# Will this change to a Trainium2 kernel pass its check?

The kernel runs 3 model parts in a row (bertl, mixerl, mpt1b) on the 8 cores of one Trainium2 chip. It is written with Tile and Bass and kept as a source tree under src/, which a build step joins into one file. The check builds it, runs it in the instruction-level simulator with the race detector on, and compares the outputs with a reference. The source before the change passes.

## The change

~~~diff
--- a/src/bertl/attention.py
+++ b/src/bertl/attention.py
@@ -54,7 +54,6 @@
         s.ends(s.pe.last(), *(a[n] for n in ("wq", "wk", "wv", "xT0", "xT1")))
         k.max_banks = (7, 0, 6, 1, 2, 3, 4, 5, 0, 1)
         run(scores.maxima(k, 1, 1, 4))
-        k.stream.open()
         names = [f"x{j}" for j in range(10)] + [f"p{i}" for i in range(4)]
         names += ["ident", "ones", "vecs0", "cols0", "bias", "q0", "q1", "k0", "k1", "v", "bv", "nm", "part", "neg", "ls", "rec"]
         leave(k, names)
--- a/src/common/norms.py
+++ b/src/common/norms.py
@@ -1,4 +1,4 @@
-from src.common.ctx import ALU
+from src.common.ctx import ACT, ALU
 def half_stats(k, ln, h, src, *after):
     s = k.s
     s.dve.wait(*after)
@@ -18,11 +18,15 @@
     return line.mark(line.eng.tensor_scalar(out=out, in0=src, scalar1=mean, scalar2=r, op0=ALU.subtract, op1=ALU.mult))
 def affine16(k, out, t, src, mean, r, gain, bias, m, p):
     s, v = k.s, k.nc.vector
-    s.dve.wait(m)
-    s.dve.wait(s.dve.mark(v.tensor_scalar(out=t[0], in0=src, scalar1=mean, scalar2=None, op0=ALU.subtract)))
-    s.dve.wait(s.dve.mark(v.tensor_tensor(out=t[1], in0=t[0], in1=gain, op=ALU.mult)), p)
+    s.act.wait(m)
+    for n in range(2):
+        c = slice(512 * n, 512 * n + 512)
+        d = s.act.mark(k.nc.scalar.activation(out=t[0][:, c], in_=src[:, c], func=ACT.Identity, scale=-1.0, bias=mean))
+        s.dve.wait(d)
+        g = s.dve.mark(v.tensor_tensor(out=t[1][:, c], in0=t[0][:, c], in1=gain[:, c], op=ALU.mult))
+    s.dve.wait(g, p)
     s.dve.wait(s.dve.mark(v.tensor_scalar(out=t[0], in0=t[1], scalar1=r, scalar2=None, op0=ALU.mult)))
-    return s.dve.mark(v.tensor_tensor(out=out, in0=t[0], in1=bias, op=ALU.add))
+    return s.dve.mark(v.tensor_tensor(out=out, in0=bias, in1=t[0], op=ALU.subtract))
 def affine(k, line, out, t, src, mean, r, gain, bias, m=None, p=None):
     line.wait(m)
     m = line.mark(line.eng.scalar_tensor_tensor(out=t, in0=src, scalar=mean, in1=gain, op0=ALU.subtract, op1=ALU.mult))
--- a/src/common/output.py
+++ b/src/common/output.py
@@ -2,8 +2,8 @@
 Q = 16
 def buffers(k):
     return [k.nc.dram_tensor(f"every{i}", list(o.shape), BF, addr_space="Shared") for i, o in enumerate(k.outs[:2])]
-def gather_rows(link, dst, src):
-    return link.gather(dst, src, "R (j q) c -> S (j R q) c", q=Q)
+def gather_rows(link, dst, src, group=None):
+    return link.gather(dst, src, "R (j q) c -> S (j R q) c", group=group, q=Q)
 def store(k, out, src, act=False):
     with k.tc.If((k.pid_both if act else k.pid) == 0):
         (k.nc.scalar if act else k.nc.sync).dma_start(out=out, in_=src)
--- a/src/common/stream.py
+++ b/src/common/stream.py
@@ -31,13 +31,11 @@
         rows = src[:, c0 : c0 + m].rearrange("(k p) m -> p k m", p=128)
         step = max(1, 1024 // m)
         return [(tensor, tensor[:, i : i + step, :], rows[:, i : i + step, :]) for i in range(0, kt, step)]
-    def _load(self, pieces, ring, gate=0):
+    def _load(self, pieces, ring, gate=False):
         k, sems, counts, done = self.k, self.rings[ring], [0] * ring, {}
         with self._section(done):
             if gate:
-                if gate > self.gates:
-                    self.open()
-                k.nc.sync.wait_ge(self.gate_sem, gate)
+                self._gate()
             for r, (tensor, out, src) in zip(self._next(ring, len(pieces)), pieces):
                 if counts[r]:
                     k.nc.sync.wait_ge(sems[r], counts[r])
@@ -46,18 +44,18 @@
                 done.setdefault((sems[r], counts[r]), []).append(tensor[:])
     def weight(self, tensor, src, c0=0):
         self._load(self._pieces(tensor, src, c0), HEAD)
-    def open(self):
+    def _gate(self):
         self.gates += 1
         self.k.nc.tensor.nop().then_inc(self.gate_sem, 1)
+        self.k.nc.sync.wait_ge(self.gate_sem, self.gates)
     def turn(self):
         with self._section({}):
-            self.open()
-            self.k.nc.sync.wait_ge(self.gate_sem, self.gates)
+            self._gate()
     def later(self, weights, order=(0,) * 4):
         pieces = [iter(self._pieces(*w)) for w in weights]
         self.waiting += [next(pieces[i]) for i in order]
-    def drip(self, n=1, opened=False):
+    def drip(self, n=1):
         if n and self.waiting:
-            self._load(self.waiting[:n], DRIP, self.gates + (not opened))
+            self._load(self.waiting[:n], DRIP, True)
             del self.waiting[:n]
 
--- a/src/schedule.py
+++ b/src/schedule.py
@@ -52,8 +52,8 @@
     k.stream.drip(drips)
 def send_part(k, link, dst, src, group=None):
     link.scatter(k.a[dst][:], k.a[src][:], "R (S q) n -> S (R q) n", group=group, S=8)
-def rows_out(k, link, i, first, last, src):
-    output.gather_rows(link, k.every[i][128 * first : 128 * last, :], src)
+def rows_out(k, link, i, first, last, src, group=None):
+    output.gather_rows(link, k.every[i][128 * first : 128 * last, :], src, group)
 def store_tiles(k, i, first, last):
     out, src = (t[128 * first : 128 * last, :].rearrange("(a e) c -> e a c", e=16) for t in (k.outs[i], k.every[i]))
     output.store(k, out, src)
@@ -66,7 +66,6 @@
         k.pid = k.nc.sync.partition_id()
         k.pid_both = k.nc.partition_id([EngineType.SP, EngineType.Activation])
         link.scatter(a["recvA"][:], a["mixA"][:], "R p S t -> S p R t")
-        k.stream.drip(4, opened=True)
         residual.start_a(k)
         outproj.project_a(k)
         group_b(k, lambda k: outproj.flip(k, "A"))
@@ -92,7 +91,7 @@
         units(0, range(4))
         units(1, (0,))
         part(0)
-        units(1, (1,), 4)
+        units(1, (1,), 8)
         units(1, (2, 3))
         outproj.project_b(k)
         part(1)
@@ -102,12 +101,11 @@
         consts.columns(k, "vecs1", "cols1", 6)
         consts.selectors(k)
         residual.keep(k, "B")
-        units(2, (3,))
+        units(2, (3,), 4)
         units(3, (0,))
         part(2)
         part(3)
-        units(3, (1,), 4)
-        units(3, (2, 3))
+        units(3, (1, 2, 3))
         secondnorm.add_kept(k, "A")
         part(4)
         part(5)
@@ -126,7 +124,7 @@
 def third_link(k):
     a = k.a
     outs = (*(f"alln{c}" for c in range(4)), *(f"mrp{j}" for j in range(6)), *(f"rp{j}" for j in range(6, 10)), "palln0", "palln1")
-    with Link(k, "channels", 12, [*(a[n][:] for n in outs), k.every[0][768:1280, :], k.every[1][0:512, :]]) as link:
+    with Link(k, "channels", 11, [*(a[n][:] for n in outs), k.every[1][0:512, :]]) as link:
         behind = link.group(4)
         down(k, "wd", "hidB", 1, "part7", drips=4)
         for j in (6, 7):
@@ -187,12 +185,14 @@
         secondnorm.add_up(k, "B", [6, 7, 8, 9])
         k.stream.drip(2)
         secondnorm.second_norm(k, "B")
-        rows_out(k, link, 0, 6, 10, a["y0B"][:])
 def fourth_link(k):
     a = k.a
     assert not k.stream.waiting
     copies = ((i, j, j + 1) for i, j in (*((1, j) for j in range(4)), *((0, j) for j in range(4, 10)), (1, 4), (1, 5)))
-    with Link(k, "mpt", 15, [a[f"prp{i}"][:] for i in range(8)] + [k.every[1][512:768, :]] + [a[f"all_y2{p}{g}"][:] for p in "acb" for g in range(2)]) as link:
+    outs = [f"prp{i}" for i in range(8)] + [f"all_y2{p}{g}" for p in "acb" for g in range(2)]
+    with Link(k, "mpt", 15, [*(a[n][:] for n in outs), k.every[0][768:1280, :], k.every[1][512:768, :]]) as link:
+        rest = link.group(2)
+        rows_out(k, link, 0, 6, 10, a["y0B"][:], rest)
         halves = [a[f"palln{h}"] for h in range(2)]
         started = [mlp.begin(k, a["pwu00"], halves, m) for m in range(2)]
         for m in range(8):
@@ -200,7 +200,7 @@
             store_tiles(k, *next(copies))
             if m == 6:
                 finish.finish_last(k)
-                rows_out(k, link, 1, 4, 6, a["y1"][64:96])
+                rows_out(k, link, 1, 4, 6, a["y1"][64:96], rest)
         for i, (g, n) in enumerate(mpt1b.PIECES):
             if i < 4:
                 store_tiles(k, *next(copies))
~~~

## Review

The change touches the stream gates, affine16, the links and gather_rows. What is the order of the four links in the schedule, and where do the drips and gathers stand in the first link?

~~~text
$ cat -n src/schedule.py | sed -n '1,80p'
1	from concourse.mybir import EngineType
2	from src.bertl import config as bertl
3	from src.bertl import loads as bertl_loads
4	from src.bertl import outproj, residual, secondnorm
5	from src.bertl import plan as bertl_plan
6	from src.bertl.attention import group_a, group_b
7	from src.common import consts, gain, layout, mlp, plan, rows, stream
8	from src.common.arena import Arena, plan_of
9	from src.common.ctx import Ctx
10	from src.common.exchange import Link
11	from src.common import output
12	from src.common.section import Sems
13	from src.common.warm import warm
14	from src.mixerl import channelnorm, finish, tokenmix, tokennorm
15	from src.mixerl import config as mixerl
16	from src.mixerl import loads as mixerl_loads
17	from src.mixerl import plan as mixerl_plan
18	from src.mpt1b import config as mpt1b
19	from src.mpt1b import finish as mpt1b_finish
20	from src.mpt1b import fold, norm
21	from src.mpt1b import loads as mpt1b_loads
22	from src.mpt1b import plan as mpt1b_plan
23	def run(tc, ins, outs):
24	    k = Ctx(tc, ins, outs)
25	    k.a = Arena(tc.nc, plan_of([plan.PLAN, bertl_plan.PLAN, mixerl_plan.PLAN, mpt1b_plan.PLAN]))
26	    k.sems, k.stream = Sems(tc), stream.Stream(k)
27	    k.every = output.buffers(k)
28	    with tc.manual_schedule():
29	        tc.nc.scalar.preload_act_table_set("natural_log_exp_and_others")
30	        bertl_loads.head(k)
31	        rows.table(k)
32	        consts.matrices(k)
33	        bertl_loads.value_bias(k)
34	        consts.other_heads(k)
35	        bertl_loads.own_rows(k)
36	        mixerl_loads.rows(k)
37	        bertl_loads.rest(k)
38	        bertl_loads.vectors(k, "vecs1", mixerl.VECS)
39	        mixerl_loads.weights(k)
40	        mpt1b_loads.early(k)
41	        rows.broadcast(k, *("r_" + n for n, _ in (*bertl_loads.ROWS, *mixerl_loads.ROWS)))
42	        first_link(k)
43	        second_link(k)
44	        third_link(k)
45	        fourth_link(k)
46	def up(k, w, x, hid, m, layer, drips=0):
47	    cols, col = ("cols0", bertl.COL["b_up"]) if layer == "bertl" else ("cols1", mixerl.COL["b_c0up"])
48	    mlp.up(k, k.a[w], k.a[x], k.a[hid], m, k.a[cols], col)
49	    k.stream.drip(drips)
50	def down(k, w, hid, j, part, drips=0):
51	    mlp.down(k, k.a[w], k.a[hid], j, k.a[part])
52	    k.stream.drip(drips)
53	def send_part(k, link, dst, src, group=None):
54	    link.scatter(k.a[dst][:], k.a[src][:], "R (S q) n -> S (R q) n", group=group, S=8)
55	def rows_out(k, link, i, first, last, src):
56	    output.gather_rows(link, k.every[i][128 * first : 128 * last, :], src)
57	def store_tiles(k, i, first, last):
58	    out, src = (t[128 * first : 128 * last, :].rearrange("(a e) c -> e a c", e=16) for t in (k.outs[i], k.every[i]))
59	    output.store(k, out, src)
60	def first_link(k):
61	    a = k.a
62	    with Link(k, "attention", 6, [a[n][:] for n in ("recvA", "recvB", *(f"allxA{c}" for c in range(4)))]) as link:
63	        mpt1b_loads.up(k)
64	        mpt1b_loads.down(k)
65	        group_a(k)
66	        k.pid = k.nc.sync.partition_id()
67	        k.pid_both = k.nc.partition_id([EngineType.SP, EngineType.Activation])
68	        link.scatter(a["recvA"][:], a["mixA"][:], "R p S t -> S p R t")
69	        k.stream.drip(4, opened=True)
70	        residual.start_a(k)
71	        outproj.project_a(k)
72	        group_b(k, lambda k: outproj.flip(k, "A"))
73	        for c in range(4):
74	            link.gather(a[f"allxA{c}"][:], a[f"x1TA{c}"][:], "R p k t -> S p R k t")
75	        link.scatter(a["recvB"][:], a["mixB"][:], "R p S t -> S p R t")
76	        k.nc.scalar.preload_act_table_set("gelu_apprx_tanh_and_others")
77	        warm(k, 4, 0)
78	        residual.biases(k)
79	        residual.keep(k, "A")
80	def second_link(k):
~~~

The schedule lines showed the first link. How do link two and the first part of link three order their gathers and drips?

~~~text
$ cat -n src/schedule.py | sed -n '80,159p'
80	def second_link(k):
81	    a = k.a
82	    outs = [a[n][:] for n in ("allxB", *(f"rp{j}" for j in range(6)), "ht", "ot")]
83	    with Link(k, "tokens", 8, [*outs, k.every[0][0:768, :]]) as link:
84	        def units(c, ms, drips=0):
85	            for m in ms:
86	                up(k, "wu", f"allxA{c}", f"hidA{c}", m, "bertl", drips)
87	        early = link.group(4)
88	        def part(j):
89	            c, at = layout.chunk(j)
90	            down(k, "wd", f"hidA{c}", at, f"part{j}")
91	            send_part(k, link, f"rp{j}", f"part{j}", early if j < 4 else None)
92	        units(0, range(4))
93	        units(1, (0,))
94	        part(0)
95	        units(1, (1,), 4)
96	        units(1, (2, 3))
97	        outproj.project_b(k)
98	        part(1)
99	        units(2, (0, 1, 2))
100	        outproj.flip_b(k)
101	        link.gather(a["allxB"][:], a["x1TB"][:], "R p k t -> S p R k t")
102	        consts.columns(k, "vecs1", "cols1", 6)
103	        consts.selectors(k)
104	        residual.keep(k, "B")
105	        units(2, (3,))
106	        units(3, (0,))
107	        part(2)
108	        part(3)
109	        units(3, (1,), 4)
110	        units(3, (2, 3))
111	        secondnorm.add_kept(k, "A")
112	        part(4)
113	        part(5)
114	        for tiles in ([0, 1, 2, 3], [4], [5]):
115	            secondnorm.add_up(k, "A", tiles)
116	        secondnorm.second_norm(k, "A")
117	        rows_out(k, link, 0, 0, 3, a["y0A"][0:48])
118	        tokennorm.norm(k)
119	        link.scatter(a["ht"][:], a["h"][:], "R (j q) (S c) -> S (R q) j c", hold=True, S=8, q=16)
120	        rows_out(k, link, 0, 3, 6, a["y0A"][48:96])
121	        for m in range(4):
122	            up(k, "wu", "allxB", "hidB", m, "bertl", drips=4 * (m == 0))
123	        down(k, "wd", "hidB", 0, "part6")
124	        tokenmix.mix(k)
125	        link.scatter(a["ot"][:], a["o2"][:], "R (S q) j c -> S (j q) (R c)", hold=True, S=8, q=16)
126	def third_link(k):
127	    a = k.a
128	    outs = (*(f"alln{c}" for c in range(4)), *(f"mrp{j}" for j in range(6)), *(f"rp{j}" for j in range(6, 10)), "palln0", "palln1")
129	    with Link(k, "channels", 12, [*(a[n][:] for n in outs), k.every[0][768:1280, :], k.every[1][0:512, :]]) as link:
130	        behind = link.group(4)
131	        down(k, "wd", "hidB", 1, "part7", drips=4)
132	        for j in (6, 7):
133	            send_part(k, link, f"rp{j}", f"part{j}", behind)
134	        gain.fold(k, "cwu", "cols1", mixerl.COL["g_c0"], mixerl.COL["b_c0"], mixerl.COL["b_c0up"], 0)
135	        channelnorm.norm(k)
136	        down(k, "wd", "hidB", 2, "part8")
137	        warm(k, 4, 0)
138	        channelnorm.flip(k)
139	        for c in range(4):
140	            link.gather(a[f"alln{c}"][:], a[f"n1T{c}"][:], "R p k t -> S p R k t")
141	        channelnorm.keep(k)
142	        down(k, "wd", "hidB", 3, "part9")
143	        warm(k, 4, 0)
144	        for j in (8, 9):
145	            send_part(k, link, f"rp{j}", f"part{j}", behind)
146	        early = link.group(3)
147	        folds = iter(range(16))
148	        def unit(name, n_folds, drips=0):
149	            if isinstance(name, tuple):
150	                up(k, "cwu", f"alln{name[0]}", f"mhid{name[0]}", name[1], "mixerl", drips)
151	            else:
152	                c, at = layout.chunk(name)
153	                down(k, "cwd", f"mhid{c}", at, f"mpart{name}", drips)
154	                if name < 4:
155	                    send_part(k, link, f"mrp{name}", f"mpart{name}", early if name < 3 else None)
156	            for _ in range(n_folds):
157	                fold.fold(k, next(folds))
158	        for m in range(4):
159	            unit((0, m), 1)
~~~

Lines 80 to 159 showed links two and most of three; the fourth link was not shown yet. What do the remaining lines of the third link and the whole fourth link order, and what reads every[0] rows 768 to 1280?

~~~text
$ cat -n src/schedule.py | sed -n '159,221p'
159	            unit((0, m), 1)
160	        unit((1, 0), 1)
161	        unit(0, 1)
162	        for m in range(1, 4):
163	            unit((1, m), 1, drips=2 * (m % 2))
164	        for m in range(4):
165	            unit((2, m), 1, drips=2 * (m == 1))
166	        for j in range(1, 4):
167	            unit(j, 1)
168	        finish.add_kept(k)
169	        unit((3, 0), 0)
170	        finish.add_first(k)
171	        finish.finish_first(k, lambda *sums: norm.norm(k, *sums))
172	        k.stream.turn()
173	        for j in (0, 2):
174	            store_tiles(k, 0, j, j + 2)
175	        for m in range(1, 4):
176	            unit((3, m), 0)
177	        norm.flip(k)
178	        for h in range(2):
179	            link.gather(a[f"palln{h}"][:], a[f"pnT{h}"][:], "R p k t -> S p R k t")
180	        rows_out(k, link, 1, 0, 4, a["y1"][0:64])
181	        mpt1b_finish.odd_rows(k)
182	        last = link.group(2)
183	        for j in (4, 5):
184	            unit(j, 0)
185	            send_part(k, link, f"mrp{j}", f"mpart{j}", last)
186	        secondnorm.add_kept(k, "B")
187	        secondnorm.add_up(k, "B", [6, 7, 8, 9])
188	        k.stream.drip(2)
189	        secondnorm.second_norm(k, "B")
190	        rows_out(k, link, 0, 6, 10, a["y0B"][:])
191	def fourth_link(k):
192	    a = k.a
193	    assert not k.stream.waiting
194	    copies = ((i, j, j + 1) for i, j in (*((1, j) for j in range(4)), *((0, j) for j in range(4, 10)), (1, 4), (1, 5)))
195	    with Link(k, "mpt", 15, [a[f"prp{i}"][:] for i in range(8)] + [k.every[1][512:768, :]] + [a[f"all_y2{p}{g}"][:] for p in "acb" for g in range(2)]) as link:
196	        halves = [a[f"palln{h}"] for h in range(2)]
197	        started = [mlp.begin(k, a["pwu00"], halves, m) for m in range(2)]
198	        for m in range(8):
199	            mlp.up(k, a[f"pwu{m // 4}0"], halves, a["phid"], m, None, 0, wm=m % 4, begun=started[m] if m < 2 else None, q=mpt1b.Q)
200	            store_tiles(k, *next(copies))
201	            if m == 6:
202	                finish.finish_last(k)
203	                rows_out(k, link, 1, 4, 6, a["y1"][64:96])
204	        for i, (g, n) in enumerate(mpt1b.PIECES):
205	            if i < 4:
206	                store_tiles(k, *next(copies))
207	            mlp.down(k, a[f"pwd{n}"], a["phid"], g, a[f"ppart{i}"])
208	            link.scatter(a[f"prp{i}"][:], a[f"ppart{i}"][:], "R (S x) n -> S (R x) n", S=8)
209	            if i >= mpt1b.LAG:
210	                finish_piece(k, link, i - mpt1b.LAG)
211	        for i in range(len(mpt1b.PIECES) - mpt1b.LAG, len(mpt1b.PIECES)):
212	            finish_piece(k, link, i)
213	def finish_piece(k, link, i):
214	    g, n = mpt1b.PIECES[i]
215	    part, cols = {0: (None, None), 1: ("a", slice(0, 1024)), 2: ("c", slice(1024, 1536)), 3: ("b", slice(1536, 2048))}[n]
216	    if part:
217	        mpt1b_finish.finish(k, g, part)
218	        first, gathered = 16 * mpt1b.PARTS[part][0], k.a[f"all_y2{part}{g}"][:]
219	        src = k.a[f"y2{part}{g}"][first : first + (cols.stop - cols.start) // 8]
220	        link.gather(gathered, src, "R (b x) c -> S (R x) (b c)", x=16)
221	        output.store(k, k.outs[2][128 * g : 128 * g + 128, cols], gathered, act=i in (5, 6))
~~~

schedule.py hands Link the count 12 for the third link (11 after the change) and uses its groups and hold flag. How does a Link count its exchanges, what does a group wait for, and which semaphores carry it?

~~~text
$ cat -n src/common/exchange.py | sed -n '1,35p'
1	from src.common import layout
2	class Link:
3	    def __init__(self, k, name, sends, outs):
4	        self.k, self.name, self.n = k, name, 0
5	        self.guard = k.tc.collective(replica_groups=layout.GROUPS, shared_outs=outs, sems=sends)
6	    def __enter__(self):
7	        self.cc = self.guard.__enter__()
8	        self.k.link = self
9	        return self
10	    def __exit__(self, *exc):
11	        assert exc[0] or self.n == len(self.cc.sems), (self.name, self.n)
12	        return self.guard.__exit__(*exc)
13	    def group(self, n):
14	        self.n += 1
15	        return Group(self.cc.sems[self.n - 1], n)
16	    def _send(self, out, in_, hold, group, **word):
17	        group = group or self.group(1)
18	        inc = self.cc.remote_dma_broadcast_einops(out, in_, remote_sem=group.sem, **word)
19	        if group.add(inc, [out]) and hold is not None:
20	            self.cc.wait_inc(group.sem, group.total, acquire=group.outs, block_collective=hold)
21	        return group
22	    def landed(self, group):
23	        self.cc.wait_inc(group.sem, group.total, acquire=group.outs, block_collective=True)
24	    def scatter(self, out, in_, pattern, hold=False, group=None, **sizes):
25	        return self._send(out, in_, hold, group, rearrange=pattern, sizes=sizes or None)
26	    def gather(self, out, in_, pattern, hold=False, group=None, **sizes):
27	        return self._send(out, in_, hold, group, repeat=pattern, sizes=sizes or None)
28	class Group:
29	    def __init__(self, sem, n):
30	        self.sem, self.left, self.total, self.outs = sem, n, 0, []
31	    def add(self, inc, outs):
32	        self.left -= 1
33	        self.total += inc
34	        self.outs += outs
35	        return self.left == 0
~~~

Lines 194 to 203 of the listing, read with the diff, show that copies yields (0, 6) at m equal to 6, ahead of the second member of group rest. exchange.py showed that wait_inc is issued when the last member is added. Which lines of the Tile modules define the collective context, its wait_inc and the treatment of shared_outs?

~~~text
$ grep -rnE 'def (wait_inc|collective|collective_wait_slots|remote_dma_broadcast_einops|collective_end|_collective\w*)\b|shared_outs:|class \w*Collective' lib/concourse
(library or docs, not printed)
~~~

The grep pointed to lib/concourse/tile.py, with TileCollectiveContext at line 603, shared_outs at 692 and wait_inc at 727. How does wait_inc tie the acquire list to later readers of the shared outputs?

~~~text
$ cat -n lib/concourse/tile.py | sed -n '685,764p'
(library or docs, not printed)
~~~

tile.py lines 737 to 754 say that acquire puts a core's later reads and writes of the named buffers behind the arrivals, and that a marker without block_collective executes nothing by default (a wait for a kept semaphore does execute); the lines shown did not settle earlier reads. affine16 now reads src on ScalarE and writes t[0] there. Which lines of src/ call affine16, and with which out, t, src, gain, bias and marks?

~~~text
$ grep -rnE 'affine16|def half_stats|half_stats\(' src
src/mpt1b/norm.py:7:    marks = [norms.half_stats(k, ln, 0, banks[0], made[0])]
src/mpt1b/norm.py:8:    marks.append(norms.half_stats(k, ln, 1, banks[1], copy(1, made[1])))
src/bertl/secondnorm.py:32:        marks = [norms.half_stats(k, ln, n, x[:, n, :]) for n in range(2)]
src/bertl/outproj.py:31:        marks.append(norms.half_stats(k, a[f"ln{i}"], n, x[n], m))
src/common/norms.py:2:def half_stats(k, ln, h, src, *after):
src/common/norms.py:19:def affine16(k, out, t, src, mean, r, gain, bias, m, p):
src/mixerl/channelnorm.py:18:        marks = [norms.half_stats(k, ln, 0, pair[:96, 0, :], full[2])]
src/mixerl/channelnorm.py:19:        marks.append(norms.half_stats(k, ln, 1, pair[:96, 1, :], keep(1, full[3])))
src/mixerl/tokennorm.py:9:        marks = [norms.half_stats(k, ln, n, x[:, n * 512 : (n + 1) * 512]) for n in range(2)]
src/mixerl/tokennorm.py:11:        m = norms.affine16(k, a["h"][:], (t[:, :1024], t[:, 1024:]), x[:], mean, r, a["r_gt"][:], a["r_bt"][:], m, p)
~~~

The grep showed one caller of affine16, tokennorm.py line 11. Which marks order x, mean, r and t ahead of the new ScalarE read and writes?

~~~text
$ cat -n src/mixerl/tokennorm.py | sed -n '1,13p'
1	from src.common import norms
2	from src.common.ctx import BF
3	from src.common.section import Section
4	from src.mixerl.config import EPS
5	def norm(k):
6	    a = k.a
7	    x, ln, t = a["y0A"], a["ln4"], a["t"][:96].bitcast(BF)
8	    with Section(k, "token_norm") as s:
9	        marks = [norms.half_stats(k, ln, n, x[:, n * 512 : (n + 1) * 512]) for n in range(2)]
10	        mean, r, m, p = norms.moments(k, ln, 96, EPS, *marks)
11	        m = norms.affine16(k, a["h"][:], (t[:, :1024], t[:, 1024:]), x[:], mean, r, a["r_gt"][:], a["r_bt"][:], m, p)
12	        s.makes(m, a["h"])
13	        s.ends(m, x, ln, a["t"], a["r_gt"], a["r_bt"])
~~~

tokennorm.py hands its marks to affine16. What do half_stats and the other functions of norms.py mark, on which engine do they run, and what does m stand for?

~~~text
$ cat -n src/common/norms.py | sed -n '1,30p'
1	from src.common.ctx import ALU
2	def half_stats(k, ln, h, src, *after):
3	    s = k.s
4	    s.dve.wait(*after)
5	    return s.dve.mark(k.nc.vector.bn_stats(out=ln[: src.shape[0], 6 * h : 6 * h + 6], in_=src))
6	def moments(k, ln, rows, eps, *after):
7	    s = k.s
8	    mean, var, v, r = (ln[:rows, i : i + 1] for i in (12, 13, 14, 16))
9	    s.dve.wait(*after)
10	    m = s.dve.mark(k.nc.vector.bn_aggr(out=ln[:rows, 12:14], in_=ln[:rows, 0:12].rearrange("p (c s) -> p c s", s=6)))
11	    s.pool.wait(m)
12	    s.pool.wait(s.pool.mark(k.nc.gpsimd.tensor_scalar(out=v, in0=var, scalar1=eps, scalar2=None, op0=ALU.add)))
13	    p = s.pool.mark(k.nc.gpsimd.tensor_tensor(out=r, in0=v, in1=k.a["power"][:rows], op=ALU.pow))
14	    s.ends(p, k.a["power"])
15	    return mean, r, m, p
16	def center(k, line, out, src, mean, r, *after):
17	    line.wait(*after)
18	    return line.mark(line.eng.tensor_scalar(out=out, in0=src, scalar1=mean, scalar2=r, op0=ALU.subtract, op1=ALU.mult))
19	def affine16(k, out, t, src, mean, r, gain, bias, m, p):
20	    s, v = k.s, k.nc.vector
21	    s.dve.wait(m)
22	    s.dve.wait(s.dve.mark(v.tensor_scalar(out=t[0], in0=src, scalar1=mean, scalar2=None, op0=ALU.subtract)))
23	    s.dve.wait(s.dve.mark(v.tensor_tensor(out=t[1], in0=t[0], in1=gain, op=ALU.mult)), p)
24	    s.dve.wait(s.dve.mark(v.tensor_scalar(out=t[0], in0=t[1], scalar1=r, scalar2=None, op0=ALU.mult)))
25	    return s.dve.mark(v.tensor_tensor(out=out, in0=t[0], in1=bias, op=ALU.add))
26	def affine(k, line, out, t, src, mean, r, gain, bias, m=None, p=None):
27	    line.wait(m)
28	    m = line.mark(line.eng.scalar_tensor_tensor(out=t, in0=src, scalar=mean, in1=gain, op0=ALU.subtract, op1=ALU.mult))
29	    line.wait(m, p)
30	    return line.mark(line.eng.scalar_tensor_tensor(out=out, in0=t, scalar=r, in1=bias, op0=ALU.mult, op1=ALU.add))
~~~

norms.py line 10 makes m a VectorE mark after bn_aggr, and tokennorm.py line 13 ends x, ln and t at the last mark. The read of every[0] goes through output.store. What does output.py issue on the sync queue for a store, and does any wait on arrivals stand in it?

~~~text
$ cat -n src/common/output.py | sed -n '1,9p'
1	from src.common.ctx import BF
2	Q = 16
3	def buffers(k):
4	    return [k.nc.dram_tensor(f"every{i}", list(o.shape), BF, addr_space="Shared") for i, o in enumerate(k.outs[:2])]
5	def gather_rows(link, dst, src):
6	    return link.gather(dst, src, "R (j q) c -> S (j R q) c", q=Q)
7	def store(k, out, src, act=False):
8	    with k.tc.If((k.pid_both if act else k.pid) == 0):
9	        (k.nc.scalar if act else k.nc.sync).dma_start(out=out, in_=src)
~~~

output.py lines 8 and 9 issue a bare DMA with no arrival wait of its own. The grep placed TileCollectiveContext at tile.py line 603. What does that class text say of accesses to shared outputs between send and wait?

~~~text
$ cat -n lib/concourse/tile.py | sed -n '603,682p'
(library or docs, not printed)
~~~

The class text in tile.py says that the acquire and acquire_for_writing lists of wait_inc state when data is ready, and that the token does not imply it. The question left is whether the check reports the store of every[0] rows 768 to 896 at m equal to 6 as a race. That the detector covers this DRAM access between cores was not seen; it is likely.

## Verdict

1. The change moves the gather of every[0][768:1280] from third_link (schedule.py 190) to fourth_link and puts it in a group of two; the second member is sent in the branch at m == 6.
2. Before, it was a group of one, so exchange.py 19-20 issued wait_inc with the send, ahead of all fourth_link stores. Now the wait comes with the second send.
3. Risk that weighs most: copies (194) gives (1,0) to (1,3) at m 0-3, then (0,4), (0,5) and, at m == 6, (0,6). Line 200 stores before the branch at 201. The store reads rows 768:896 of every[0] with a bare DMA (output.py 8-9), ahead of the wait. By tile.py 739-741 a core's later reads and writes of the acquired buffers are held until the data has arrived, and 628-630 say that the token implies no readiness. The remote writes are unordered with that read: data race. (0,7) follows the wait.
4. Counts: the third link has 11 groups, the fourth 1+8+6 = 15; both fit.
5. affine16: ScalarE waits for m, VectorE for each half; the last mark covers x and t. The sign is undone by bias minus t[0].
6. Open: detector coverage of this DRAM access was not read.

Forecast: data race.

## The check

~~~text
tile_stack_bertl_mixerl_mpt1b.py: 41 modules, 1515 lines
E   concourse.bass_interp.WorkerRaceCondition: Worker process crashed during simulation: 1 (exit code 1)
E   Worker 1 raised bass_rust.RaceCondition: Multi-core race on every0: prior op issued by core 0, current op issued by core 0 (detected on core 0)
E   READ(every0) without proper synchronization with prior op WRITE(every0) that updates collective_6_88 to 132, but this READ only waited on collective_6_88 >= 128. The current op is SDMA packets on HWDGE queue of SP (qSPDynamicHW) engines 0,1,2,3,4,5,6,7,8,9,10,11,12,13,14,15 (#101 on engine 0).
E   Prior Instruction I-2892 :  PL RemoteDMABroadcastHostgenTriggerAnt wait:S[monotonic_255]>=R[Pool_monotonic_255_cnt] out=[dt.bfloat16@every0_set+786432:[[1, 1], [1, 524288]]] in=[dt.bfloat16@timed_kernel/y0B_2856_set:[[1024, 64], [1, 1024]]] contiguous_bytes=2048 remote_sem=137 remote_sem_name=collective_6_88 local_sem_update=SyncUpdate(sync_type='semaphore', id=148, ant_name='DMAHOSTGEN2_88', update_mode='sem-add-imm', update_value=16, update_reg=None) src_stride_d=0 src_stride_i=4194304 src_stride_j=262144 dst_stride_s=32768 dst_stride_i=262144 dst_stride_j=2048 dim_i=4 dim_j=16 dst_shared=True cce=0 cce_dtype=0 replica_group_size=8 port_peer_only=False  layer=timed_kernel
E   Current Instruction I-3011 :  SP DMACopy wait:S[DMAHW2_88]>=16 out=[dt.bfloat16@out_0_set+786432:[[1024, 16], [16384, 8], [1, 1024]]] in=[dt.bfloat16@every0_set+786432:[[1024, 16], [16384, 8], [1, 1024]]] queue=qSPDynamicHW mode=Copy oob_is_err=True cce_op=AluOpType.bypass single_packet=False ant_dge_precooked=False  update:S[DMAHW2_88]+=16 layer=timed_kernel
E   Prior WRITE AP: PhysicalAccessPattern(ap=[[131072, 4], [1024, 16], [1, 1024]], offset=786432, dtype=dt.bfloat16, dynamic_ap_info=None, memref='every0', memsetref='every0_set', shape_register=None, bass_ap=None)
E   Current READ AP: PhysicalAccessPattern(ap=[[1024, 16], [16384, 8], [1, 1024]], offset=786432, dtype=dt.bfloat16, dynamic_ap_info=None, memref='every0', memsetref='every0_set', shape_register=None, bass_ap=None)
E   Shadow view of prior WRITE:1663
E   Shadow view of current READ:1672
E   Prior Instruction Traceback:
E     File "test_sim_stack_bertl_mixerl_mpt1b.py", line 1161, in test_tile_stack_bertl_mixerl_mpt1b
E       _rtest()
E     File "test_sim_stack_bertl_mixerl_mpt1b.py", line 867, in test_tile_stack_bertl_mixerl_mpt1b
E       _ret = tile_stack_bertl_mixerl_mpt1b_kernel(tc, ins, outs)
E     File "src/main.py:6, in tile_stack_bertl_mixerl_mpt1b_kernel
E       schedule__run(tc, ins, outs)
E     File "src/schedule.py:45, in schedule__run
E       schedule__fourth_link(k)
E     File "src/schedule.py:195, in schedule__fourth_link
E       schedule__rows_out(k, link, 0, 6, 10, a["y0B"][:], rest)
E     File "src/schedule.py:56, in schedule__rows_out
E       common_output__gather_rows(link, k.every[i][128 * first : 128 * last, :], src, group)
E     File "src/common/output.py:6, in common_output__gather_rows
E       return link.gather(dst, src, "R (j q) c -> S (j R q) c", group=group, q=common_output__Q)
E     File "src/common/exchange.py:27, in gather
E       return self._send(out, in_, hold, group, repeat=pattern, sizes=sizes or None)
E     File "src/common/exchange.py:18, in _send
E       inc = self.cc.remote_dma_broadcast_einops(out, in_, remote_sem=group.sem, **word)
E     File "concourse/tile.py", line 989, in remote_dma_broadcast_einops
E     File "concourse/bass.py", line 830, in remote_dma_broadcast_einops
E   Current Instruction Traceback:
E     File "test_sim_stack_bertl_mixerl_mpt1b.py", line 1161, in test_tile_stack_bertl_mixerl_mpt1b
E       _rtest()
E     File "test_sim_stack_bertl_mixerl_mpt1b.py", line 867, in test_tile_stack_bertl_mixerl_mpt1b
E       _ret = tile_stack_bertl_mixerl_mpt1b_kernel(tc, ins, outs)
E     File "src/main.py:6, in tile_stack_bertl_mixerl_mpt1b_kernel
E       schedule__run(tc, ins, outs)
E     File "src/schedule.py:45, in schedule__run
...
E       common_output__store(k, out, src)
E     File "src/common/output.py:9, in common_output__store
E       (k.nc.scalar if act else k.nc.sync).dma_start(out=out, in_=src)
E   caused by RuntimeError: in instruction I-3011: OpDebugInfo(OpDebugInfoData { op_name: None, tensorizer_id: None, filename: Some("tile_stack_bertl_mixerl_mpt1b.py"), lineno: Some(984), bass_funcname: Some("common_output__store"), kernel_name: Some("test_tile_stack_bertl_mixerl_mpt1b:timed_kernel"), 
1 failed
~~~

## Finding the cause

The check answered the open question: the detector reported READ(every0) on core 0 against the WRITE(every0) sent from schedule.py line 195, waited on at 128 where 132 was needed. The patch moves one store call in fourth_link. Does the check pass when the seventh store is traced behind the wait for group rest?

The message names SP DMACopy I-3011 reading every0 at element offset 786432, which is row 768 of 1024 columns, against the broadcast of y0B from schedule.py line 195. The read had waited for collective_6_88 at 128, the write brings it to 132. The change put that gather in group rest, whose second member is sent in the m == 6 branch. exchange.py lines 19 and 20 trace wait_inc only with the last member. The loop of fourth_link calls store_tiles ahead of that branch, and the seventh item of copies is (0, 6), rows 768 to 896. Its DMA was therefore traced before the wait_inc that acquires every[0][768:1280], which holds back later accesses of those rows. Tracing the store behind the branch puts it after that wait.

~~~diff
--- a/src/schedule.py
+++ b/src/schedule.py
@@ -197,10 +197,10 @@
         started = [mlp.begin(k, a["pwu00"], halves, m) for m in range(2)]
         for m in range(8):
             mlp.up(k, a[f"pwu{m // 4}0"], halves, a["phid"], m, None, 0, wm=m % 4, begun=started[m] if m < 2 else None, q=mpt1b.Q)
-            store_tiles(k, *next(copies))
             if m == 6:
                 finish.finish_last(k)
                 rows_out(k, link, 1, 4, 6, a["y1"][64:96], rest)
+            store_tiles(k, *next(copies))
         for i, (g, n) in enumerate(mpt1b.PIECES):
             if i < 4:
                 store_tiles(k, *next(copies))
~~~

The check likely passes. The store of (0, 6) then waits for all arrivals of group rest, and the six stores before it keep their order and read rows that earlier links delivered. The semaphore count stays at 15. A second fault hidden behind the race is possible but less likely.

~~~text
tile_stack_bertl_mixerl_mpt1b.py: 41 modules, 1515 lines
Relative error of output 0 in the simulator: 3.329e-03
Relative error of output 1 in the simulator: 5.073e-03
Relative error of output 2 in the simulator: 5.772e-03
1 passed
~~~

The fix was run again with one part left out at a time (lines of the changed kernel):
- src/schedule.py:200: needed; without it: E   StopIteration
- src/schedule.py:204: needed; without it: E   AssertionError: relative error 7.744639e-01 > 2e-2 in output 0

## Why

The change to src/schedule.py sends the gather of y0B, which fills every[0] rows 768 to 1280, in fourth_link instead of third_link, as the first member of group rest; the second is sent at m == 6. In src/common/exchange.py, lines 19 and 20 trace wait_inc with a group's last member. The loop called store_tiles ahead of the m == 6 branch, and its seventh item was (0, 6), rows 768 to 896. The detector raised RaceCondition on every0: the SP DMA had waited for collective_6_88 at 128, while the write brings it to 132. Moving that store call behind the branch, with the rest kept, made the check pass.

In these versions, the store of (0, 6) raced where it was traced ahead of the wait_inc that acquires its rows, and held where traced behind it.

Read before the verdict: src/schedule.py:1-80, src/schedule.py:80-159, src/schedule.py:159-221, src/common/exchange.py:1-35, lib/concourse/tile.py:685-764, src/mixerl/tokennorm.py:1-13, src/common/norms.py:1-30, src/common/output.py:1-9, lib/concourse/tile.py:603-682.
